# Will this change to a Trainium2 kernel pass its check?

The kernel runs 3 model parts in a row (pythia1b, helium, granmoe) on the 8 cores of one Trainium2 chip. It is written with Tile and Bass and kept as a source tree under src/, which a build step joins into one file. The check builds it, runs it in the instruction-level simulator with the race detector on, and compares the outputs with a reference. The source before the change passes.

## The change

~~~diff
--- a/src/common/evacuate.py
+++ b/src/common/evacuate.py
@@ -14,6 +14,15 @@
     else:
         bank.free = k.dve.up(engine.tensor_scalar_add(out, in_, column))
     return bank.free
+def add_tensor(k, bank, ready, out, in_, other, column=None):
+    nc = k.nc
+    wait(nc.vector, ready)
+    if column is None:
+        inst = nc.vector.tensor_tensor(out=out, in0=in_, in1=other, op=ALU.add)
+    else:
+        inst = nc.vector.scalar_tensor_tensor(out=out, in0=in_, scalar=column, in1=other, op0=ALU.add, op1=ALU.add)
+    bank.free = k.dve.up(inst)
+    return bank.free
 def add_then_scale(k, bank, ready, out, in_, column, factor):
     wait(k.nc.vector, ready)
     bank.free = k.dve.up(k.nc.vector.tensor_scalar(out=out, in0=in_, scalar1=column, scalar2=factor, op0=ALU.add, op1=ALU.mult))
--- a/src/common/rows.py
+++ b/src/common/rows.py
@@ -9,7 +9,6 @@
     there = evacuate.copy(k, nc.vector, bank, done, rows[:], bank.b[0:Q, 0:512].rearrange("p (t f) -> p t f", t=2))
     s.frees(done, *own)
     s.frees(there, rows)
-def store(k, rows, dram, out, first):
-    k.x.gather_rows(dram[:, :, :], rows[:])
+def store(k, dram, out, first):
     k.nc.sync.dma_start(out=out[first:first + 2 * Q, :].rearrange("(t p) f -> p t f", p=Q), in_=dram[:, :, :])
 
--- a/src/granmoe/keys.py
+++ b/src/granmoe/keys.py
@@ -1,4 +1,4 @@
-from src.common import evacuate, transpose
+from src.common import evacuate
 from src.common.names import P
 from src.common.order import wait
 from src.granmoe.config import PAIRS, TILES
@@ -8,8 +8,9 @@
     wait(nc.tensor, bank.free)
     for j, n in TILES:
         src = p.keys[j][0:n, 2 * i:2 * i + 2, :].rearrange("p b e -> p (b e)")
-        done = transpose.into(k, bank, [(bank.b[:, P * j:P * j + n], src)], n)
-    there = evacuate.copy(k, nc.scalar if i % 2 else nc.vector, bank, done, p.kt[:, i, 0:320], bank.b[:, 0:320])
+        inst = nc.tensor.matmul(bank.f[:, P * j:P * j + n], lhsT=src, rhs=k.use(k.ident)[0:n, 0:n], start=True, stop=True)
+    done = k.pe.up(inst)
+    there = evacuate.copy(k, nc.scalar if i % 2 else nc.vector, bank, done, p.kt[:, i, 0:320], bank.f[:, 0:320])
     s.frees(done, *p.keys)
     s.frees(there, p.kt)
 def pairs(k, s, which):
--- a/src/granmoe/norm.py
+++ b/src/granmoe/norm.py
@@ -3,7 +3,7 @@
 from src.common.order import wait
 from src.granmoe.config import EPS, K, ROWS
 from src.helium.config import LAST
-def emit(k, s):
+def rows(k, s):
     nc, p, he = k.nc, k.gr, k.he
     bank = k.banks.next(s)
     wait(nc.tensor, bank.free)
@@ -19,13 +19,16 @@
     squared = k.act.up(nc.scalar.activation(out=p.sq[:], in_=p.y1[:], func=ACT.Square))
     gain = setup.columns(k, "granmoe_g_a", K).unsqueeze(2).to_broadcast([128, K, ROWS])
     h = k.dve.up(nc.vector.tensor_tensor(out=p.h[:], in0=p.y1[:], in1=gain, op=ALU.mult), after=there)
+    s.frees(done, he.last_recv, *k.py.y)
+    s.frees(h, p.y1, p.h)
+    s.frees(squared, p.y1)
+    return h, squared
+def root(k, s, squared):
+    p = k.gr
     bank = k.banks.next(s)
     summed = rms.add_squares(k, bank.f[:, 0:ROWS], [p.sq[:, c, :] for c in range(K)], True, True, bank.free, squared)
-    root = rms.inverse_root(k, bank, summed, bank.f[:, 0:ROWS], p.root[:], 128 * K, k.use(k.eps)[:, 0:1])
-    s.frees(done, he.last_recv, *k.py.y)
+    there = rms.inverse_root(k, bank, summed, bank.f[:, 0:ROWS], p.root[:], 128 * K, k.use(k.eps)[:, 0:1])
     s.frees(summed, p.sq)
-    s.frees(h, p.y1, p.h)
-    s.frees(squared, p.y1)
-    s.frees(root, p.root)
-    return h, root
+    s.frees(there, p.root)
+    return there
 
--- a/src/granmoe/plan.py
+++ b/src/granmoe/plan.py
@@ -6,9 +6,9 @@
         self.w_q = a("tail", 0, "g_w_q", [P, K, P], BF, (0, 9))
         self.w_kv = a("tail", 2048, "g_w_kv", [P, K, P], BF, (0, 9))
         self.rot = a("tail", 4096, "g_rot", [P, 3, P], BF, (0, 9))
-        self.sel = a("att", 9984, "g_sel", [P, 2, P], BF, (0, 1))
-        self.swp = a("att", 10496, "g_swp", [P, 2, P], BF, (0, 1))
-        self.angles = a("att", 11008, "g_angles", [P, 2, 32], BF, (0, 1))
+        self.sel = a("hid", 0, "g_sel", [P, 2, P], BF, (0, 2))
+        self.swp = a("hid", 512, "g_swp", [P, 2, P], BF, (0, 2))
+        self.angles = a("hid", 1024, "g_angles", [P, 2, 32], BF, (0, 2))
         self.w_o = a("mlp", 36864, "g_w_o", [P, 2, 1024], BF, (7, 9))
         self.keys = [a("hm", 3072 * j, f"g_keys{j}", [P, 24, 64], BF, (7, 8)) for j in range(3)]
         self.v = [a("att", 5376 + 3072 * j, f"g_v{j}", [P, 24, 64], BF, (5, 9)) for j in range(3)]
--- a/src/helium/fold.py
+++ b/src/helium/fold.py
@@ -2,12 +2,12 @@
 from src.helium.config import ROWS
 from src.pythia1b.config import LATE
 def tile(k, s, j):
-    nc, p = k.nc, k.he
+    p = k.he
     bank = k.banks.next(s)
     res = k.py.own[LATE][j]
-    done = fold.parts(k, bank, bank.f[:, 0:ROWS], [p.recv[:, r, j, :] for r in range(8)] + [res[:]])
-    there = evacuate.copy(k, nc.vector, bank, done, p.own[j][:], bank.f[:, 0:ROWS])
-    s.frees(done, p.recv, res)
-    s.frees(there, p.own[j])
+    done = fold.parts(k, bank, bank.f[:, 0:ROWS], [p.recv[:, r, j, :] for r in range(8)])
+    there = evacuate.add_tensor(k, bank, done, p.own[j][:], bank.f[:, 0:ROWS], res[:])
+    s.frees(done, p.recv)
+    s.frees(there, p.own[j], res)
     return there
 
--- a/src/helium/gate.py
+++ b/src/helium/gate.py
@@ -32,7 +32,8 @@
         up = half(k, s, bank, p.w_up, f, ROWS)
         if f == 0:
             next(squares), next(squares)
-            root = next(squares)
+            root, first = next(squares), up
         finish(k, s, bank, f, up, root)
     s.frees(up, *p.w_gate, *p.w_up, *p.h)
+    return first
 
--- a/src/helium/plan.py
+++ b/src/helium/plan.py
@@ -14,7 +14,8 @@
         self.h = [a("part", 6144 + 3072 * j, f"h{j}", [P, 8, ROWS], BF, (7, 7)) for j in range(2)]
         self.hid = [a("hid", 384 * f, f"h_hid{f}", [P, ROWS], BF, (7, 8)) for f in range(len(FF))]
         self.part = a("part", 6144, "h_part", [P, 16, ROWS], BF, (8, 9))
-        self.recv = a("late", 0, "h_recv", [P, 8, 2, ROWS], BF, (8, 10))
+        self.recv = a("early", 8192, "h_recv", [P, 8, 2, ROWS], BF, (9, 10))
+        self.recv_dram = k.nc.dram_tensor("h_recv_dram", [P, 8, 2, ROWS], BF)
         self.last = a("small", 11520, "last_part", [P, 8, 24], BF, (8, 9))
         self.last_recv = a("small", 0, "last_recv", [P, 8, 8, 24], BF, (0, 9))
         self.own = [a("small", 7680 + 384 * j, f"h_own{j}", [P, ROWS], BF, (9, 10)) for j in range(2)]
--- a/src/pythia1b/fold.py
+++ b/src/pythia1b/fold.py
@@ -1,12 +1,12 @@
 from src.common import evacuate, fold
 from src.pythia1b.config import HALF, columns
 def tile(k, s, half, j):
-    nc, p = k.nc, k.py
+    p = k.py
     bank = k.banks.next(s)
     recv, out = p.recv[half][j], p.own[half][j]
-    done = fold.parts(k, bank, bank.f[:, 0:HALF], [recv[:, r, :] for r in range(8)] + [p.xct[:, j, columns(half)]])
-    there = evacuate.add_column(k, nc.vector, bank, done, out[:], bank.f[:, 0:HALF], p.bias[:, j:j + 1])
-    s.frees(done, recv, p.xct)
-    s.frees(there, out, p.bias)
+    done = fold.parts(k, bank, bank.f[:, 0:HALF], [recv[:, r, :] for r in range(8)])
+    there = evacuate.add_tensor(k, bank, done, out[:], bank.f[:, 0:HALF], p.xct[:, j, columns(half)], p.bias[:, j:j + 1])
+    s.frees(done, recv)
+    s.frees(there, out, p.bias, p.xct)
     return there
 
--- a/src/pythia1b/load.py
+++ b/src/pythia1b/load.py
@@ -3,8 +3,11 @@
 from src.pythia1b.config import K
 def rows(k, s):
     p, x = k.py, k.ins["pythia1b_x"]
-    for i in range(3):
-        k.stream.load(s, p.x[i], p.x[i][:], x[i * P:(i + 1) * P, :], k.nc.scalar)
+    for c in range(4):
+        cols = slice(512 * c, 512 * c + 512)
+        k.mark["x0", c] = k.stream.load(s, p.x[0], p.x[0][:, cols], x[0:P, cols], k.nc.scalar)
+    for i in (1, 2):
+        k.mark["x", i] = k.stream.load(s, p.x[i], p.x[i][:], x[i * P:(i + 1) * P, :], k.nc.scalar)
 def angles(k):
     names = zip(k.py.angles, ("pythia1b_cos", "pythia1b_sin"))
     return [(t, t[:, :, 32 * h:32 * h + 32], k.ins[name][:, :].rearrange("(t p) n -> p t n", p=P)) for t, name in names for h in range(2)]
--- a/src/pythia1b/norm.py
+++ b/src/pythia1b/norm.py
@@ -1,7 +1,8 @@
 from src.common import evacuate, transpose
 from src.common.names import ACT, ALU, P
-from src.common.order import Section, wait
+from src.common.order import wait
 def chunk(k, i, c):
+    wait(k.nc.vector, k.mark["x0", c] if i == 0 else k.mark["x", i])
     k.mark["stats"] = k.dve.up(k.nc.vector.bn_stats(out=k.py.stats[:, i, c, :], in_=k.py.x[i][:, 512 * c:512 * c + 512]))
 def root(k, i):
     nc, p = k.nc, k.py
@@ -31,25 +32,24 @@
     nc, p = k.nc, k.py
     half = p.x[i][:, 1024 * h:1024 * h + 1024]
     return k.dve.up(nc.vector.tensor_scalar(out=half, in0=half, scalar1=p.mv[:, i, 0:1], scalar2=p.mv[:, i, 3:4], op0=ALU.subtract, op1=ALU.mult), after=m)
-def emit(k):
+def emit(k, s):
     nc, p = k.nc, k.py
     act, dve = nc.scalar, nc.vector
     scaled = []
-    with Section(k) as s:
-        for c in range(4):
-            chunk(k, 0, c)
-        m = root(k, 0)
-        for i in (1, 2):
-            chunk(k, i, 0)
-            scaled.append(scale_on_act(k, i - 1, factors(k, i - 1, m)))
-            for c in range(1, 4):
-                chunk(k, i, c)
-            m = root(k, i)
-        m = factors(k, 2, m)
-        halves = [scale_on_dve(k, 2, h, m) for h in range(2)]
-        for i, marks, readers in ((0, scaled[:1] * 2, (act, act)), (1, scaled[1:] * 2, (dve, dve)), (2, halves, (dve, act))):
-            for h in range(2):
-                turn(k, s, i, h, marks[h], readers[h])
-        s.frees(halves[1], p.stats, p.mv)
-        s.frees(scaled[1], p.mv)
+    for c in range(4):
+        chunk(k, 0, c)
+    m = root(k, 0)
+    for i in (1, 2):
+        chunk(k, i, 0)
+        scaled.append(scale_on_act(k, i - 1, factors(k, i - 1, m)))
+        for c in range(1, 4):
+            chunk(k, i, c)
+        m = root(k, i)
+    m = factors(k, 2, m)
+    halves = [scale_on_dve(k, 2, h, m) for h in range(2)]
+    for i, marks, readers in ((0, scaled[:1] * 2, (act, act)), (1, scaled[1:] * 2, (dve, dve)), (2, halves, (dve, act))):
+        for h in range(2):
+            turn(k, s, i, h, marks[h], readers[h])
+    s.frees(halves[1], p.stats, p.mv)
+    s.frees(scaled[1], p.mv)
 
--- a/src/pythia1b/plan.py
+++ b/src/pythia1b/plan.py
@@ -32,7 +32,7 @@
         self.hid = [[a("hid", 3072 * (1 - h) + 384 * f, f"hid{h}{f}", [P, HALF], BF, (4, 5) if h else (6, 9)) for f in range(FF_TILES)] for h in range(2)]
         self.part = [[a("part", 3072 * j, f"part{h}{j}", [P, 8, HALF], BF, (5, 6) if h else (9, 10)) for j in range(2)] for h in range(2)]
         self.recv = [None, [a("late", 3072 * j, f"recv1{j}", [P, 8, HALF], BF, (0, 6)) for j in range(2)]]
-        self.recv[0] = [a("early", 8192 + 3072 * j, f"recv0{j}", [P, 8, HALF], BF, (9, 10)) for j in range(2)]
+        self.recv[0] = [a("late", 3072 * j, f"recv0{j}", [P, 8, HALF], BF, (7, 10)) for j in range(2)]
         self.y = [a("late", 6144 + 3072 * j, f"y{j}", [P, 8, HALF], BF, (0, 9)) for j in range(2)]
         self.own = [[a("small", 6144 + 768 * (1 - h) + 384 * j, f"own{h}{j}", [P, HALF], BF, (5, 10)) for j in range(2)] for h in range(2)]
         self.rows = [a("small", 8448 + 1024 * (1 - h), f"rows{h}", [Q, 2, 256], BF, (6, 10)) for h in range(2)]
--- a/src/schedule.py
+++ b/src/schedule.py
@@ -1,7 +1,7 @@
 from src.common import rows, setup
 from src.common.exchange import Exchange
 from src.common.kernel import Kernel
-from src.common.order import Section
+from src.common.order import Section, wait
 from src.granmoe import keys, load as granmoe_load, mix as granmoe_mix, norm as granmoe_norm, output, project as granmoe_project
 from src.granmoe import rotation, scores as granmoe_scores
 from src.granmoe.plan import Plan as GranmoePlan
@@ -15,9 +15,10 @@
     k = Kernel(tc, ins, outs)
     setup.place(k)
     k.py, k.he, k.gr = PythiaPlan(k), HeliumPlan(k), GranmoePlan(k)
-    targets = [*k.py.recv[LATE], *k.py.recv[EARLY], *k.py.y, k.he.recv, k.he.last_recv, k.gr.recv, *k.py.dram, k.he.dram]
+    targets = [*k.py.recv[LATE], *k.py.recv[EARLY], *k.py.y, k.he.last_recv, k.gr.recv]
+    drams = [k.he.recv_dram[:, :, :, :], *(t[:, :, :] for t in (*k.py.dram, k.he.dram))]
     with tc.manual_schedule():
-        k.x = Exchange(k, [t[:] if len(t.shape) < 3 or t not in (*k.py.dram, k.he.dram) else t[:, :, :] for t in targets], 14)
+        k.x = Exchange(k, [t[:] for t in targets] + drams, 14)
         first_rows(k)
         attention_and_late_rows(k)
         late_exchange(k)
@@ -28,17 +29,18 @@
     k.arena.close()
 def first_rows(k):
     weights = load.weights(k)
+    setup.early(k)
     with Section(k) as s:
         load.rows(k, s)
         k.stream.batch(s, k.small[0], k.vectors[0].loads(), k.nc.scalar)
+        k.stream.run(s, weights[:4])
         k.stream.batch(s, k.small[1], k.vectors[1].loads() + load.angles(k) + granmoe_load.angles(k), k.nc.sync)
-        k.stream.run(s, weights)
+        k.stream.run(s, weights[4:])
         k.stream.run(s, granmoe_load.projections(k))
-    setup.early(k)
-    norm.emit(k)
-    rotation.emit(k)
+        norm.emit(k, s)
     load.residual(k)
     project.emit(k)
+    rotation.emit(k)
 def attention_and_late_rows(k):
     p = k.py
     with Section(k) as s:
@@ -54,16 +56,14 @@
         mix.values(k, s, EARLY)
         up.tiles(k, s, LATE, (5, 6, 7))
         s.frees(k.mark["scores"], p.q, p.k)
+    with Section(k) as s:
+        tables.residual(k, s)
     for j, which in enumerate((EVEN, ODD)):
         with Section(k) as s:
-            if j == 0:
-                k.stream.run(s, granmoe_load.cache(k, "v"))
             down.tiles(k, s, LATE, which)
         k.x.scatter_parts(p.recv[LATE][j][:], p.part[LATE][j][:])
 def late_exchange(k):
     p = k.py
-    with Section(k) as s:
-        tables.residual(k, s)
     with Section(k) as s:
         up.tiles(k, s, EARLY, (0, 1, 2))
         fold.tile(k, s, LATE, 0)
@@ -73,54 +73,66 @@
     k.x.gather_tiles(p.y[1][:], p.own[LATE][1][:])
     with Section(k) as s:
         up.tiles(k, s, EARLY, (3, 4, 5, 6, 7))
+        rows.turn(k, s, p.own[LATE], p.rows[LATE])
+def helium(k):
+    p = k.py
     with Section(k) as s:
+        gains = helium_norm.gains(k, s)
+        first = gate.emit(k, s, gains, helium_norm.squares(k, s))
+        wait(k.nc.sync, first)
         k.stream.run(s, helium_load.down(k))
+        k.stream.run(s, granmoe_load.cache(k, "v"))
         k.stream.run(s, granmoe_load.cache(k, "k"))
         k.stream.run(s, granmoe_load.output(k))
-def helium(k):
-    with Section(k) as s:
-        gains = helium_norm.gains(k, s)
-        gate.emit(k, s, gains, helium_norm.squares(k, s))
+    k.x.gather_rows(p.dram[LATE][:, :, :], p.rows[LATE][:])
+    rows.store(k, p.dram[LATE], k.outs[0], 192)
     with Section(k) as s:
         helium_down.tiles(k, s, range(8))
     k.x.send(k.he.last_recv[:], k.he.last[:], repeat="R p d t -> S p R d t")
     with Section(k) as s:
         helium_down.tiles(k, s, range(8, 16))
-        keys.pairs(k, s, range(12))
         output.zeros(k, s)
-    k.x.send(k.he.recv[:], k.he.part[:], rearrange="R p (S a) t -> S p R a t")
+    k.x.send(k.he.recv_dram[:, :, :, :], k.he.part[:], rearrange="R p (S a) t -> S p R a t")
 def granmoe(k):
     p = k.py
     with Section(k) as s:
-        h, root = granmoe_norm.emit(k, s)
-        there = granmoe_project.emit(k, s, h, root)
-        new = granmoe_project.turn(k, s, there)
-        there = granmoe_scores.emit(k, s)
-        down.tiles(k, s, EARLY, EVEN[:4])
-        there = granmoe_mix.turn(k, s, there)
-        there = granmoe_mix.values(k, s, there, new)
-        output.project(k, s, there)
-    k.x.send(k.gr.recv[:], k.gr.part[:], repeat="R p n -> S p R n")
-    with Section(k) as s:
-        down.tiles(k, s, EARLY, EVEN[4:])
+        down.tiles(k, s, EARLY, EVEN)
     k.x.scatter_parts(p.recv[EARLY][0][:], p.part[EARLY][0][:])
     with Section(k) as s:
-        down.tiles(k, s, EARLY, ODD)
+        keys.pairs(k, s, range(12))
+        down.tiles(k, s, EARLY, ODD[:2])
+        h, squared = granmoe_norm.rows(k, s)
+        down.tiles(k, s, EARLY, ODD[2:3])
+        root = granmoe_norm.root(k, s, squared)
+        there = granmoe_project.emit(k, s, h, root)
+        down.tiles(k, s, EARLY, ODD[3:4])
+        new = granmoe_project.turn(k, s, there)
+        down.tiles(k, s, EARLY, ODD[4:5])
+        there = granmoe_scores.emit(k, s)
+        down.tiles(k, s, EARLY, ODD[5:7])
+        there = granmoe_mix.turn(k, s, there)
+        down.tiles(k, s, EARLY, ODD[7:8])
     k.x.scatter_parts(p.recv[EARLY][1][:], p.part[EARLY][1][:])
+    with Section(k) as s:
+        k.stream.load(s, k.he.recv, k.he.recv[:], k.he.recv_dram[:, :, :, :])
+    with Section(k) as s:
+        there = granmoe_mix.values(k, s, there, new)
+        marks = [helium_fold.tile(k, s, j) for j in range(2)]
+        output.project(k, s, there)
+        rows.turn(k, s, k.he.own, k.he.rows, *marks)
+    k.x.send(k.gr.recv[:], k.gr.part[:], repeat="R p n -> S p R n")
+    k.x.gather_rows(k.he.dram[:, :, :], k.he.rows[:])
 def ends(k):
     p = k.py
     with Section(k) as s:
+        fold.tile(k, s, EARLY, 0)
+    with Section(k) as s:
+        there = fold.tile(k, s, EARLY, 1)
+        rows.turn(k, s, p.own[EARLY], p.rows[EARLY], there)
+    k.x.gather_rows(p.dram[EARLY][:, :, :], p.rows[EARLY][:])
+    with Section(k) as s:
         output.finish(k, s)
-    k.nc.sync.dma_start(out=k.outs[2][:, :], in_=k.gr.rows[:])
-    with Section(k) as s:
-        rows.turn(k, s, p.own[LATE], p.rows[LATE])
-    rows.store(k, p.rows[LATE], p.dram[LATE], k.outs[0], 192)
-    with Section(k) as s:
-        marks = [helium_fold.tile(k, s, j) for j in range(2)]
-        rows.turn(k, s, k.he.own, k.he.rows, *marks)
-    rows.store(k, k.he.rows, k.he.dram, k.outs[1], 0)
-    with Section(k) as s:
-        marks = [fold.tile(k, s, EARLY, j) for j in range(2)]
-        rows.turn(k, s, p.own[EARLY], p.rows[EARLY], *marks)
-    rows.store(k, p.rows[EARLY], p.dram[EARLY], k.outs[0], 0)
+    k.nc.scalar.dma_start(out=k.outs[2][:, :], in_=k.gr.rows[:])
+    rows.store(k, k.he.dram, k.outs[1], 0)
+    rows.store(k, p.dram[EARLY], k.outs[0], 0)
 
~~~

## Review

No result has been printed yet; the diff moves tiles between regions, reorders sections and adds a DRAM receive buffer. How do Section, wait and frees order a read or overwrite, and which waits does a Section insert at its start or end?

~~~text
$ cat -n src/common/order.py | sed -n '1,52p'
1	class Count:
2	    def __init__(self, tc, name):
3	        self.name, self.sem = name, tc.alloc_semaphore(name)
4	        self.n = 0
5	        self.entry = 0
6	        self.seen = {}
7	    def up(self, inst, after=None, by=1):
8	        if after is not None and after[1] > after[0].entry:
9	            inst.wait_op(after[0].sem, after[1] - after[0].entry, "sem-ge")
10	        inst.then_inc(self.sem, by)
11	        self.n += by
12	        return self, self.n
13	def wait(engine, *marks):
14	    for mark in marks:
15	        if mark is None:
16	            continue
17	        count, value = mark
18	        if value > count.entry and value > count.seen.get(engine, 0):
19	            engine.wait_ge(count.sem, value - count.entry)
20	            count.seen[engine] = value
21	class Section:
22	    def __init__(self, k):
23	        self.k, self.done, self.last, self.constants = k, {}, {}, {}
24	    def __enter__(self):
25	        for count in self.k.counts:
26	            count.entry = count.n
27	            count.seen = {}
28	        self.guard = self.k.tc.tile_critical(done=self.done)
29	        self.guard.__enter__()
30	        self.banks = {}
31	        self.k.section = self
32	        return self
33	    def frees(self, mark, *tensors):
34	        count, value = mark
35	        assert value > count.entry, "a mark from before this section"
36	        for t in tensors:
37	            before = self.last.get((t.name, count.name))
38	            self.last[t.name, count.name] = (count, max(value, before[1] if before else 0), t)
39	    def __exit__(self, *exc):
40	        if exc[0] is None:
41	            for bank in self.banks.values():
42	                if bank.free is not None and bank.free[1] > bank.free[0].entry:
43	                    self.frees(bank.free, bank.tensor)
44	            for count, value, t in self.last.values():
45	                self.done.setdefault((count.sem, value - count.entry), []).append(t[:])
46	            for count in self.k.counts:
47	                if count.n > count.entry:
48	                    self.done.setdefault((count.sem, count.n - count.entry), [])
49	            if self.done:
50	                self.done[next(iter(self.done))].extend(t[:] for t in self.constants.values())
51	            self.k.section = None
52	        return self.guard.__exit__(*exc)
~~~

src/common/arena.py is the likely placer of tiles by region, offset and interval. How are the interval numbers of a plan entry used, and does the arena itself insert any ordering between tiles that share bytes?

~~~text
$ cat -n src/common/arena.py | sed -n '1,38p'
1	from concourse import mybir
2	from src.common.names import BF, F32
3	REGIONS = {
4	    "const": 2816,
5	    "late": 12288,
6	    "small": 12288,
7	    "mlp": 73728,
8	    "early": 61440,
9	    "hm": 12288,
10	    "att": 14592,
11	    "hid": 6144,
12	    "part": 12288,
13	    "tail": 4864,
14	}
15	class Arena:
16	    def __init__(self, nc):
17	        self.nc = nc
18	        self.base, at = (nc.sbuf_base + 31) // 32 * 32, 0
19	        self.guard = nc.sbuf_tensor("arena", [128, sum(REGIONS.values())], mybir.dt.uint8)
20	        self.guard.__enter__()
21	        self.start = {}
22	        for name, size in REGIONS.items():
23	            self.start[name] = at
24	            at += size
25	        self.placed = []
26	    def close(self):
27	        self.guard.__exit__(None, None, None)
28	    def place(self, region, at, name, shape, dtype, phases):
29	        size = {BF: 2, F32: 4}[dtype]
30	        for n in shape[1:]:
31	            size *= n
32	        assert at % 32 == 0 and at + size <= REGIONS[region], (name, at, size, REGIONS[region])
33	        lo = self.start[region] + at
34	        for other, a, b, life in self.placed:
35	            if lo < b and a < lo + size:
36	                assert phases[0] > life[1] or life[0] > phases[1], f"{name} {phases} meets {other} {life}"
37	        self.placed.append((name, lo, lo + size, phases))
38	        return self.nc.alloc_sbuf_tensor_at(name, shape, dtype, offset=self.base + lo)
~~~

order.py shows that wait skips marks from before the section entry and that exit hands per-tensor done values to tile_critical; arena.py shows that phases are only a build assertion. What does Exchange do with semaphores?

~~~text
$ grep -rnE . src/common/exchange.py
1:ALL = [list(range(8))]
2:class Exchange:
3:    def __init__(self, k, targets, slots):
4:        self.k = k
5:        self.guard = k.tc.collective(replica_groups=ALL, shared_outs=targets, sems=slots)
6:        self.cc = self.guard.__enter__()
7:        self.slot = 0
8:    def close(self):
9:        self.guard.__exit__(None, None, None)
10:    def send(self, dst, src, **pattern):
11:        sem = self.cc.sems[self.slot]
12:        self.slot += 1
13:        inc = self.cc.remote_dma_broadcast_einops(dst, src, remote_sem=sem, **pattern)
14:        self.cc.wait_inc(sem, inc, acquire=[dst])
15:    def scatter_parts(self, dst, src):
16:        self.send(dst, src, rearrange="R p S t -> S p R t")
17:    def gather_tiles(self, dst, src):
18:        self.send(dst, src, repeat="R p t -> S p R t")
19:    def gather_rows(self, dst, src):
20:        self.send(dst, src, repeat="R p t f -> S p t (R f)")
~~~

Which semaphore and count does a load raise, on which queue does it run, and what does load return, given that norm.py of the change waits on that value?

~~~text
$ cat -n src/common/stream.py | sed -n '1,23p'
1	from src.common.order import Count, wait
2	LANES = 8
3	class Stream:
4	    def __init__(self, k):
5	        self.nc = k.nc
6	        self.lanes = [Count(k.tc, f"lane{i}") for i in range(LANES)]
7	        self.last = [None] * LANES
8	        self.turn = 0
9	    def load(self, s, tensor, dst, src, queue=None):
10	        i = self.turn % LANES
11	        self.turn += 1
12	        queue = queue or self.nc.sync
13	        wait(queue, self.last[i])
14	        self.last[i] = self.lanes[i].up(queue.dma_start(out=dst, in_=src), by=16)
15	        s.frees(self.last[i], tensor)
16	        return self.last[i]
17	    def batch(self, s, count, loads, queue):
18	        for _, dst, src in loads:
19	            mark = count.up(queue.dma_start(out=dst, in_=src), by=16)
20	        s.frees(mark, *(tensor for tensor, _, _ in loads))
21	    def run(self, s, loads):
22	        for tensor, dst, src in loads:
23	            self.load(s, tensor, dst, src)
~~~

stream.py shows eight lane counts, a load's queue waiting for the former load of its lane if that load stands in the same section, and load returning its mark; exchange.py shows one semaphore slot per send with an acquire on the destination. The Pythia plan carries the moved recv0 tile. Which regions, offsets and phases do late, early, hid, att and part tiles of Pythia take, and which tiles now share bytes with recv0 at late offset 0?

~~~text
$ cat -n src/pythia1b/plan.py | sed -n '1,39p'
1	from src.common.names import BF, F32, P
2	from src.pythia1b.config import FF_TILES, HALF, K, Q, ROWS
3	class Plan:
4	    def __init__(self, k):
5	        a = k.arena.place
6	        self.w_k = a("early", 0, "w_k", [P, K, 256], BF, (0, 2))
7	        self.w_q = a("early", 8192, "w_q", [P, K, 256], BF, (0, 2))
8	        self.w_v = a("early", 16384, "w_v", [P, K, 256], BF, (0, 2))
9	        self.x = [a("early", 24576 + 4096 * i, f"x{i}", [P, 2048], BF, (0, 1)) for i in range(3)]
10	        self.xt = a("early", 36864, "xt", [P, K, ROWS], BF, (1, 2))
11	        self.ha = a("early", 49152, "ha", [P, K, ROWS], BF, (1, 2))
12	        self.hm = a("hm", 0, "hm", [P, K, ROWS], BF, (1, 6))
13	        self.w_o = a("mlp", 0, "w_o", [P, 2, 2048], BF, (0, 9))
14	        self.w_up = [a("mlp", 8192 * (1 + i), f"w_up{i}", [P, 4, 1024], BF, (0, 6)) for i in range(4)]
15	        self.w_down = [a("mlp", 8192 * (5 + i), f"w_down{i}", [P, 2, 2048], BF, (0, 9)) for i in range(4)]
16	        self.stats = a("att", 5376, "stats", [P, 3, 4, 6], F32, (1, 1))
17	        self.mv = a("att", 5664, "mv", [P, 3, 5], F32, (1, 1))
18	        self.soft = a("const", 1536, "soft", [Q, 4, 4], F32, (3, 4))
19	        self.bias = a("const", 1600, "bias_od", [P, 2], F32, (0, 10))
20	        self.xc = a("att", 0, "xc", [P, 3, 256], BF, (1, 6))
21	        self.angles = [a("att", 1536 + 384 * i, f"angles{i}", [P, 3, 64], BF, (0, 1)) for i in range(2)]
22	        self.xct = a("att", 2304, "xct", [P, 2, ROWS], BF, (0, 10))
23	        self.cos = a("att", 3840, "cos", [64, ROWS], BF, (0, 2))
24	        self.sin = a("att", 4608, "sin", [64, ROWS], BF, (0, 2))
25	        self.k = a("att", 5376, "k", [P, 2, ROWS], BF, (2, 4))
26	        self.q = a("att", 6912, "q", [P, 2, ROWS], BF, (2, 4))
27	        self.v = a("att", 8448, "v", [P, 3, 256], BF, (2, 4))
28	        self.turn = a("att", 9984, "turn", [64, 2, ROWS], F32, (2, 2))
29	        self.p = [a("att", 9984 + 768 * i, f"p{i}", [Q, ROWS], BF, (3, 4)) for i in range(4)]
30	        self.pt = [a("att", 3840, "pt_early", [P, 2, HALF], BF, (4, 4)), a("att", 13056, "pt_late", [P, 3, HALF], BF, (4, 4))]
31	        self.mix = [a("att", 1536, "mix_early", [P, 2, HALF], BF, (4, 9)), a("att", 4608, "mix_late", [P, 2, HALF], BF, (4, 5))]
32	        self.hid = [[a("hid", 3072 * (1 - h) + 384 * f, f"hid{h}{f}", [P, HALF], BF, (4, 5) if h else (6, 9)) for f in range(FF_TILES)] for h in range(2)]
33	        self.part = [[a("part", 3072 * j, f"part{h}{j}", [P, 8, HALF], BF, (5, 6) if h else (9, 10)) for j in range(2)] for h in range(2)]
34	        self.recv = [None, [a("late", 3072 * j, f"recv1{j}", [P, 8, HALF], BF, (0, 6)) for j in range(2)]]
35	        self.recv[0] = [a("early", 8192 + 3072 * j, f"recv0{j}", [P, 8, HALF], BF, (9, 10)) for j in range(2)]
36	        self.y = [a("late", 6144 + 3072 * j, f"y{j}", [P, 8, HALF], BF, (0, 9)) for j in range(2)]
37	        self.own = [[a("small", 6144 + 768 * (1 - h) + 384 * j, f"own{h}{j}", [P, HALF], BF, (5, 10)) for j in range(2)] for h in range(2)]
38	        self.rows = [a("small", 8448 + 1024 * (1 - h), f"rows{h}", [Q, 2, 256], BF, (6, 10)) for h in range(2)]
39	        self.dram = [k.nc.dram_tensor(f"y0_rows{h}", [Q, 2, 2048], BF) for h in range(2)]
~~~

The same question of shared bytes extends to Granmoe, whose plan moves g_sel, g_swp and g_angles to the hid region. Which Granmoe tiles lie in late, early, att, hm, part and mlp, and with which phases?

~~~text
$ cat -n src/granmoe/plan.py | sed -n '1,30p'
1	from src.common.names import BF, F32, P
2	from src.granmoe.config import K, KEYS, PAIRS, ROWS
3	class Plan:
4	    def __init__(self, k):
5	        a = k.arena.place
6	        self.w_q = a("tail", 0, "g_w_q", [P, K, P], BF, (0, 9))
7	        self.w_kv = a("tail", 2048, "g_w_kv", [P, K, P], BF, (0, 9))
8	        self.rot = a("tail", 4096, "g_rot", [P, 3, P], BF, (0, 9))
9	        self.sel = a("att", 9984, "g_sel", [P, 2, P], BF, (0, 1))
10	        self.swp = a("att", 10496, "g_swp", [P, 2, P], BF, (0, 1))
11	        self.angles = a("att", 11008, "g_angles", [P, 2, 32], BF, (0, 1))
12	        self.w_o = a("mlp", 36864, "g_w_o", [P, 2, 1024], BF, (7, 9))
13	        self.keys = [a("hm", 3072 * j, f"g_keys{j}", [P, 24, 64], BF, (7, 8)) for j in range(3)]
14	        self.v = [a("att", 5376 + 3072 * j, f"g_v{j}", [P, 24, 64], BF, (5, 9)) for j in range(3)]
15	        self.kt = a("early", 0, "g_kt", [P, PAIRS, KEYS], BF, (8, 9))
16	        self.y1 = a("early", 14336, "g_y1", [P, K, ROWS], BF, (9, 10))
17	        self.sq = a("early", 14720, "g_sq", [P, K, ROWS], BF, (9, 9))
18	        self.h = a("early", 15104, "g_h", [P, K, ROWS], BF, (9, 9))
19	        self.root = a("early", 15488, "g_root", [P, ROWS], F32, (9, 9))
20	        self.qkv = a("early", 15584, "g_qkv", [P, 2, ROWS], BF, (9, 9))
21	        self.qb = a("early", 15680, "g_qb", [P, PAIRS * 52], BF, (9, 9))
22	        self.vn = a("early", 16928, "g_vn", [ROWS, 64], BF, (9, 9))
23	        self.p = a("early", 17056, "g_p", [48, KEYS], BF, (9, 9))
24	        self.pt = a("early", 17728, "g_pt", [P, 3, 48], BF, (9, 9))
25	        self.mix = a("early", 18016, "g_mix", [P, 2, ROWS], BF, (9, 9))
26	        self.y2 = a("early", 18112, "g_y2", [P, K, ROWS], BF, (10, 10))
27	        self.rows = a("early", 18496, "g_rows", [ROWS, 1024], BF, (10, 10))
28	        self.soft = a("early", 20544, "g_soft", [48, 4], F32, (9, 9))
29	        self.part = a("small", 11904, "g_part", [P, 192], BF, (9, 10))
30	        self.recv = a("small", 3072, "g_recv", [P, 8, 192], BF, (0, 10))
~~~

In the printed plans the new placements share bytes only with tiles of other phases. Open hazards: norm now shares a section with its loads, so vector columns may lack a wait; granmoe_mix.values crosses a section; h_recv comes from DRAM. Which marks do norm's transposes and column reads wait for?

~~~text
$ cat -n src/pythia1b/norm.py | sed -n '1,54p'
1	from src.common import evacuate, transpose
2	from src.common.names import ACT, ALU, P
3	from src.common.order import Section, wait
4	def chunk(k, i, c):
5	    k.mark["stats"] = k.dve.up(k.nc.vector.bn_stats(out=k.py.stats[:, i, c, :], in_=k.py.x[i][:, 512 * c:512 * c + 512]))
6	def root(k, i):
7	    nc, p = k.nc, k.py
8	    m = k.dve.up(nc.vector.bn_aggr(out=p.mv[:, i, 0:2], in_=p.stats[:, i]), after=k.mark["stats"])
9	    wait(nc.scalar, m)
10	    return k.act.up(nc.scalar.activation(out=p.mv[:, i, 2:3], in_=p.mv[:, i, 1:2], func=ACT.Sqrt, bias=k.use(k.eps)[:, 1:2], scale=1.0))
11	def factors(k, i, m):
12	    nc, p = k.nc, k.py
13	    wait(nc.vector, m)
14	    m = k.dve.up(nc.vector.reciprocal(out=p.mv[:, i, 3:4], in_=p.mv[:, i, 2:3]))
15	    if i == 2:
16	        return m
17	    return k.dve.up(nc.vector.scalar_tensor_tensor(out=p.mv[:, i, 4:5], in0=p.mv[:, i, 0:1], scalar=-1.0, in1=p.mv[:, i, 3:4], op0=ALU.mult, op1=ALU.mult), after=m)
18	def scale_on_act(k, i, m):
19	    nc, p = k.nc, k.py
20	    wait(nc.scalar, m)
21	    return k.act.up(nc.scalar.activation(out=p.x[i][:], in_=p.x[i][:], func=ACT.Identity, bias=p.mv[:, i, 4:5], scale=p.mv[:, i, 3:4]))
22	def turn(k, s, i, h, m, reader):
23	    nc, p = k.nc, k.py
24	    bank = k.banks.next(s)
25	    pairs = [(bank.b[:, c * P:(c + 1) * P], p.x[i][:, (8 * h + c) * P:(8 * h + c + 1) * P]) for c in range(8)]
26	    done = transpose.into(k, bank, pairs, P, m)
27	    evacuate.copy(k, reader, bank, done, p.xt[:, 8 * h:8 * h + 8, i * P:(i + 1) * P], bank.b.rearrange("p (c t) -> p c t", c=8))
28	    s.frees(bank.free, p.xt)
29	    s.frees(done, p.x[i])
30	def scale_on_dve(k, i, h, m):
31	    nc, p = k.nc, k.py
32	    half = p.x[i][:, 1024 * h:1024 * h + 1024]
33	    return k.dve.up(nc.vector.tensor_scalar(out=half, in0=half, scalar1=p.mv[:, i, 0:1], scalar2=p.mv[:, i, 3:4], op0=ALU.subtract, op1=ALU.mult), after=m)
34	def emit(k):
35	    nc, p = k.nc, k.py
36	    act, dve = nc.scalar, nc.vector
37	    scaled = []
38	    with Section(k) as s:
39	        for c in range(4):
40	            chunk(k, 0, c)
41	        m = root(k, 0)
42	        for i in (1, 2):
43	            chunk(k, i, 0)
44	            scaled.append(scale_on_act(k, i - 1, factors(k, i - 1, m)))
45	            for c in range(1, 4):
46	                chunk(k, i, c)
47	            m = root(k, i)
48	        m = factors(k, 2, m)
49	        halves = [scale_on_dve(k, 2, h, m) for h in range(2)]
50	        for i, marks, readers in ((0, scaled[:1] * 2, (act, act)), (1, scaled[1:] * 2, (dve, dve)), (2, halves, (dve, act))):
51	            for h in range(2):
52	                turn(k, s, i, h, marks[h], readers[h])
53	        s.frees(halves[1], p.stats, p.mv)
54	        s.frees(scaled[1], p.mv)
~~~

norm.py lines 4 to 54 read x, stats, mv and eps and no vector column, and the diff adds vector waits on the x loads; its other steps chain on marks. Which old marks does granmoe_mix.values wait for or pass to frees, now that turn and project.turn stand in an earlier section?

~~~text
$ cat -n src/granmoe/mix.py | sed -n '1,33p'
1	from src.common import evacuate, transpose
2	from src.common.names import P
3	from src.common.order import wait
4	from src.granmoe.config import PAIRS, ROWS
5	TILES = [(0, 128), (1, 128), (2, 65)]
6	def turn(k, s, there):
7	    nc, p = k.nc, k.gr
8	    bank = k.banks.next(s)
9	    pairs = [(bank.b[0:n, 48 * j:48 * j + 48], p.p[:, P * j:P * j + n]) for j, n in TILES]
10	    done = transpose.into(k, bank, pairs, 48, there)
11	    evacuate.copy(k, nc.vector, bank, done, p.pt[:, 0:2, :], bank.b[:, 0:96])
12	    there = evacuate.copy(k, nc.vector, bank, done, p.pt[0:65, 2, :], bank.b[0:65, 96:144])
13	    s.frees(done, p.p)
14	    s.frees(there, p.pt)
15	    return there
16	def values(k, s, there, new):
17	    nc, p = k.nc, k.gr
18	    bank = k.banks.next(s)
19	    wait(nc.tensor, bank.free, there, new)
20	    for i in range(PAIRS):
21	        for j, n in TILES:
22	            v = p.v[j][0:n, 2 * i:2 * i + 2, :].rearrange("p b e -> p (b e)")
23	            inst = nc.tensor.matmul(bank.f[:, 4 * i:4 * i + 4], lhsT=v, rhs=p.pt[0:n, j, 4 * i:4 * i + 4], start=j == 0, stop=j == 2)
24	    done = k.pe.up(inst)
25	    wait(nc.vector, done, k.mark["mix0"])
26	    for d in range(2):
27	        r = slice(64 * d, 64 * d + 64)
28	        src = bank.f[r, 0:48].rearrange("p (i d g) -> p g i d", d=2, g=2)[:, :, :, d]
29	        there = k.dve.up(nc.vector.tensor_copy(out=p.mix[r].rearrange("p g (i d) -> p g i d", d=2)[:, :, :, d], in_=src))
30	    bank.free = there
31	    s.frees(done, p.pt, *p.v)
32	    s.frees(there, p.mix)
33	    return there
~~~

mix.py shows frees only on fresh marks, while there and new become old marks across the new boundary, leaving Tile's per-tensor records to order pt and v. Which writers of v row 64, of mix and of vn does project.py record with frees?

~~~text
$ cat -n src/granmoe/project.py | sed -n '1,46p'
1	from src.common import matmul
2	from src.common.names import ALU
3	from src.common.order import wait
4	from src.granmoe.config import K, PAIRS, ROWS
5	def emit(k, s, h, root):
6	    nc, p = k.nc, k.gr
7	    bank = k.banks.next(s)
8	    for i, w in enumerate((p.w_q, p.w_kv)):
9	        done = matmul.group(k, bank, bank.f[:, ROWS * i:ROWS * (i + 1)], [(w[:, c, :], p.h[:, c, :]) for c in range(K)], h)
10	    wait(nc.vector, done, root)
11	    factors = p.root[:].unsqueeze(1).to_broadcast([128, 2, ROWS])
12	    bank.free = k.dve.up(nc.vector.tensor_tensor(out=p.qkv[:], in0=bank.f[:, 0:2 * ROWS].rearrange("p (i b) -> p i b", i=2), in1=factors, op=ALU.mult))
13	    s.frees(done, p.h, p.w_q, p.w_kv)
14	    s.frees(bank.free, p.root, p.qkv)
15	    return bank.free
16	def turn(k, s, there):
17	    nc, p = k.nc, k.gr
18	    bank = k.banks.next(s)
19	    wait(nc.tensor, bank.free, there)
20	    for g in range(2):
21	        nc.tensor.matmul(bank.f[:, ROWS * g:ROWS * (g + 1)], lhsT=p.rot[:, g, :], rhs=p.qkv[:, 0, :], start=True, stop=True)
22	    done = k.pe.up(nc.tensor.matmul(bank.f[:, 2 * ROWS:3 * ROWS], lhsT=p.rot[0:64, 2, :], rhs=p.qkv[0:64, 1, :], start=True, stop=True))
23	    vbank = k.banks.next(s)
24	    wait(nc.tensor, vbank.free)
25	    vdone = k.pe.up(nc.tensor.transpose(vbank.b[0:ROWS, 0:64], p.qkv[64:128, 1, :], k.use(k.ident)[64:128, 64:128]))
26	    wait(nc.scalar, vdone)
27	    vbank.free = k.act.up(nc.scalar.copy(out=p.vn[:], in_=vbank.b[0:ROWS, 0:64]))
28	    wait(nc.sync, vbank.free)
29	    new = k.stream.load(s, p.v[2], p.v[2][64:65, :, :], p.vn[:])
30	    copies = ((nc.vector, nc.vector.tensor_copy, k.dve), (nc.scalar, nc.scalar.copy, k.act))
31	    marks = []
32	    for d, (engine, copy, count) in enumerate(copies):
33	        r = slice(64 * d, 64 * d + 64)
34	        wait(engine, done, k.mark["qb0"])
35	        src = bank.f[r, 0:2 * ROWS].rearrange("p (g b d) -> p b g d", g=2, d=2)[:, :, :, d]
36	        count.up(copy(out=p.qb[r].rearrange("p (b c) -> p b c", c=52)[:, :, 2 * d:2 * d + 2], in_=src))
37	        src = bank.f[r, 2 * ROWS:3 * ROWS].rearrange("p (b d) -> p b d", d=2)[:, :, d]
38	        marks.append(count.up(copy(out=p.kt[r, :, 320], in_=src)))
39	        s.frees(marks[-1], p.qb, p.kt)
40	    wait(nc.tensor, *marks)
41	    bank.free = marks[1]
42	    s.frees(done, p.rot, p.qkv)
43	    s.frees(vdone, p.qkv)
44	    s.frees(vbank.free, p.vn)
45	    s.frees(new, p.vn)
46	    return new
~~~

project.py line 29 records v[2] with the mark new through stream.load, and lines 44 and 45 record vn, so a later section has records for v; mix0 and qb0 are set elsewhere. output.py holds zeros, project and finish; the change moves project out of the section of mix.turn into a later one. What do they write, wait for and free?

~~~text
$ cat -n src/granmoe/output.py | sed -n '1,32p'
1	from src.common import evacuate, fold, matmul, transpose
2	from src.common.names import ALU, P
3	from src.common.order import wait
4	from src.granmoe.config import K, RESIDUAL, ROWS
5	def zeros(k, s):
6	    nc, p = k.nc, k.gr
7	    k.mark["qb0"] = k.dve.up(nc.vector.memset(p.qb[:], 0.0))
8	    k.mark["mix0"] = k.dve.up(nc.vector.memset(p.mix[:], 0.0))
9	    s.frees(k.mark["qb0"], p.qb)
10	    s.frees(k.mark["mix0"], p.mix)
11	def project(k, s, there):
12	    nc, p = k.nc, k.gr
13	    bank = k.banks.next(s)
14	    for d in range(K):
15	        done = matmul.group(k, bank, bank.f[:, ROWS * d:ROWS * (d + 1)], [(p.w_o[:, g, P * d:P * (d + 1)], p.mix[:, g, :]) for g in range(2)], there)
16	    sent = evacuate.copy(k, nc.vector, bank, done, p.part[:], bank.f[:, 0:K * ROWS])
17	    s.frees(done, p.mix, p.w_o)
18	    s.frees(sent, p.part)
19	def finish(k, s):
20	    nc, p = k.nc, k.gr
21	    bank = k.banks.next(s)
22	    done = fold.parts(k, bank, bank.f[:, 0:K * ROWS], [p.recv[:, r, :] for r in range(8)])
23	    wait(nc.vector, done)
24	    summed = bank.f[:, 0:K * ROWS].rearrange("p (c b) -> p c b", c=K)
25	    bank.free = there = k.dve.up(nc.vector.scalar_tensor_tensor(out=p.y2[:], in0=summed, scalar=RESIDUAL, in1=p.y1[:], op0=ALU.mult, op1=ALU.add))
26	    s.frees(done, p.recv)
27	    s.frees(there, p.y1, p.y2)
28	    bank = k.banks.next(s)
29	    turned = transpose.into(k, bank, [(bank.b[0:ROWS, P * c:P * (c + 1)], p.y2[:, c, :]) for c in range(K)], P, there)
30	    there = evacuate.copy(k, nc.vector, bank, turned, p.rows[:], bank.b[0:ROWS, :])
31	    s.frees(turned, p.y2)
32	    s.frees(there, p.rows)
~~~

output.py lines 7 to 10 record qb and mix through frees, so mix.values in a later section still has records for mix. The DRAM receive buffer stays open: which docs lines say how tile_critical finds the tensors, including DRAM, that its body reads?

~~~text
$ grep -rnE 'tile_critical|wait_inc|manual_schedule|shared_outs' docs
(library or docs, not printed)
~~~

The grep pointed to docs/trainium-docs/programming-models/02-tile.md lines 118 to 176 on critical sections. What does a section with a done record wait for at entry, on which tensors, and what must done list?

~~~text
$ cat -n docs/trainium-docs/programming-models/02-tile.md | sed -n '116,182p'
(library or docs, not printed)
~~~

For a section with done=, 02-tile.md line 153 says that Tile holds back a body instruction until prior work on its operands is over, and holds back later code that depends on what the body did with a listed tile until the value of that tile is reached, so marks that cover listed tiles may be dropped between sections. remote_dma_broadcast_einops itself was not read. Does the changed kernel pass the check?

## Verdict

1. The change merges norm with its loads, splits the Granmoe chain around down tiles, receives Helium parts in DRAM, and moves tiles and loads.
2. Norm: the section boundary ordered loads before reads; now chunk waits for each x mark, and norm.py lines 4 to 33 read no vector column. stream.py line 13 keeps lane increments serial within a section.
3. Placement: recv0 fills late 0 to 6144, below y and after recv1; h_recv fills early 8192 to 14336, ending at y1; g_sel, g_swp and g_angles precede the hid tiles. The phases printed satisfy arena.py line 36.
4. Peers writing recv0 over recv1: own is sent after fold read recv1, and helium follows the acquired y, as exchange.py line 14 shows.
5. keys.pairs now shares the section of scores: project.py line 40 makes PE wait for later DVE and ACT marks, which cover earlier kt copies on these engines.
6. mix.values drops old marks: pt, v and mix are listed by mix.py line 14, stream.py line 15 and output.py line 10, so Tile orders them.
7. The heaviest risk is recv_dram, read in a section without being listed. 02-tile.md line 153 gives the data wait for a body with done=. The einops pattern for DRAM, rows.turn and the AP scalar stay unread, so they are open but weighed as likely harmless.

Forecast: passes.

## The check

~~~text
tile_stack_pythia1b_helium_granmoe.py: 48 modules, 1261 lines
Relative error of output 0 in the simulator: 4.121e-03
Relative error of output 1 in the simulator: 4.894e-03
Relative error of output 2 in the simulator: 4.996e-03
1 passed
~~~

## What the pass rests on

The check passed, as forecast, and the wait in chunk of src/pythia1b/norm.py stands as the replacement for a section boundary. Which lines of src/pythia1b/norm.py now hold that wait and other vector waits, so that the smallest patch removes just one?

~~~text
$ grep -rnE 'wait\(|after=|bn_stats' src/pythia1b/norm.py
5:    wait(k.nc.vector, k.mark["x0", c] if i == 0 else k.mark["x", i])
6:    k.mark["stats"] = k.dve.up(k.nc.vector.bn_stats(out=k.py.stats[:, i, c, :], in_=k.py.x[i][:, 512 * c:512 * c + 512]))
9:    m = k.dve.up(nc.vector.bn_aggr(out=p.mv[:, i, 0:2], in_=p.stats[:, i]), after=k.mark["stats"])
10:    wait(nc.scalar, m)
14:    wait(nc.vector, m)
18:    return k.dve.up(nc.vector.scalar_tensor_tensor(out=p.mv[:, i, 4:5], in0=p.mv[:, i, 0:1], scalar=-1.0, in1=p.mv[:, i, 3:4], op0=ALU.mult, op1=ALU.mult), after=m)
21:    wait(nc.scalar, m)
34:    return k.dve.up(nc.vector.tensor_scalar(out=half, in0=half, scalar1=p.mv[:, i, 0:1], scalar2=p.mv[:, i, 3:4], op0=ALU.subtract, op1=ALU.mult), after=m)
~~~

The companion look lists the waits of norm.py. Whether a vector read of x ahead of its DMA is reported by the byte check or by the race detector is open: which lines of the library raise either message?

~~~text
$ grep -rnE 'uninitialized|RaceCondition' lib/concourse
(library or docs, not printed)
~~~

The library greps pointed to race_detector.pyi lines 41 to 54 and 141 and to bass_interp_rust.pyi lines 453 and 1131. Which docs lines say what the simulator reports when an engine reads SBUF before the DMA that fills it has landed?

~~~text
$ grep -rnE 'uninitialized|potentially conflicting' docs
(library or docs, not printed)
~~~

The docs grep showed just a PSUM page on conflicting bytes and did not settle which check reports an early read of x; norm.py line 5 is the one wait of chunk. Does the kernel fail once that line is gone, and by which report?

The wait in chunk of src/pythia1b/norm.py line 5 makes the vector engine wait for the lane mark of each load of x. The section boundary between loads and norm gave that order before; inside one section Tile adds no wait between instructions of the body. Without the line, bn_stats on the vector engine reads x0 while its column DMAs from the scalar queue are still in flight, with no semaphore between them. The race detector should likely name that read and the DMA write of x0.

~~~diff
--- a/src/pythia1b/norm.py
+++ b/src/pythia1b/norm.py
@@ -2,7 +2,6 @@
 from src.common.names import ACT, ALU, P
 from src.common.order import wait
 def chunk(k, i, c):
-    wait(k.nc.vector, k.mark["x0", c] if i == 0 else k.mark["x", i])
     k.mark["stats"] = k.dve.up(k.nc.vector.bn_stats(out=k.py.stats[:, i, c, :], in_=k.py.x[i][:, 512 * c:512 * c + 512]))
 def root(k, i):
     nc, p = k.nc, k.py
~~~

The check fails with a data race: RaceCondition between the vector engine's bn_stats read of x0 and the DMA that writes x0; an uninitialized read of x0 is the less likely report.

~~~text
tile_stack_pythia1b_helium_granmoe.py: 48 modules, 1260 lines
E   concourse.bass_interp.WorkerFailure: Worker process crashed during simulation: 1 (exit code 1), 2 (exit code 1), 3 (exit code 1), 5 (exit code 1), 6 (exit code 1), 8 (exit code 1)
E   Worker 1 raised RuntimeError: Attempt to read data for sbuf tensor timed_kernel/x0_106 (id: 19) accessed memory that's uninitialized [len(self.mem_ids) = 151]
E   caused by RuntimeError: in instruction I-321: OpDebugInfo(OpDebugInfoData { op_name: None, tensorizer_id: None, filename: Some("tile_stack_pythia1b_helium_granmoe.py"), lineno: Some(912), bass_funcname: Some("pythia1b_norm__chunk"), kernel_name: Some("test_tile_stack_pythia1b_helium_granmoe:timed_kernel"), 
E   (The other workers' errors are in this exception's `raised`, and on stderr.)
1 failed
~~~

## Why

In the source before, the loads of x and norm.emit stood in separate Sections; in the changed kernel they share one. There, in src/pythia1b/norm.py, chunk makes the vector engine wait for the lane mark of an x load before bn_stats reads what it loaded. With that line the check passed; without it, worker 1 raised a RuntimeError in pythia1b_norm__chunk for reading uninitialized memory of x0. The runs isolate this line, shown on x0 alone, not the moved tiles, h_recv_dram or the split Granmoe chain.

The forecast of that try slipped in naming the report: it put RaceCondition first, but worker 1's printed error is the uninitialized read.

Here bn_stats on x held with a section boundary after the loads in the source before, held with lane-mark waits in the changed kernel, and failed on x0 with neither.

Read before the verdict: src/common/order.py:1-52, src/common/arena.py:1-38, src/common/stream.py:1-23, src/pythia1b/plan.py:1-39, src/granmoe/plan.py:1-30, src/pythia1b/norm.py:1-54, src/granmoe/mix.py:1-33, src/granmoe/project.py:1-46, src/granmoe/output.py:1-32, docs/trainium-docs/programming-models/02-tile.md:116-182.
